# Will this change to a Trainium2 kernel pass its check?

The kernel runs 3 model parts in a row (llama1b, internvit, internlm) on the 8 cores of one Trainium2 chip. It is written with Tile and Bass and kept as a source tree under src/, which a build step joins into one file. The check builds it, runs it in the instruction-level simulator with the race detector on, and compares the outputs with a reference. The source before the change passes.

## The change

~~~diff
--- a/src/common/attention.py
+++ b/src/common/attention.py
@@ -1,19 +1,17 @@
-from src.common.arena import Banks
 from src.common.base import ACT, ALU, BF16, F32, P, X, blocks
 from src.common.flip import flip
 class Attention:
-    def __init__(self, k, prefix, heads, tiles, q, key, v, put, causal):
-        self.kit, self.prefix, self.heads, self.tiles, self.q, self.k, self.v, self.put, self.causal = k, prefix, heads, tiles, q, key, v, put, causal
-    def banks(self, s, wide, flips, av):
-        arena = self.kit.arena
-        self.s, self.flips, self.av = Banks(arena, "s", s[0], s[1], wide), Banks(arena, "pT", *flips), Banks(arena, "av", *av)
-        self.wide = wide * 512
+    def __init__(self, k, prefix, heads, tiles, q, key, v, put, causal, banks):
+        self.kit, self.prefix, self.heads, self.tiles, self.q, self.k, self.v, self.put, self.causal, self.banks = k, prefix, heads, tiles, q, key, v, put, causal, banks
+    def bank(self, item, which, shape, dtype=F32):
+        of = self.banks(item["i"])[which]
+        return self.kit.arena.bank(of[item["n"] % len(of)], shape, dtype, ("s", "pT", "av")[which])
     def keys(self, i):
         return (i + 1) * P if self.causal else self.tiles * P
     def score(self, item):
         kit, i, h = self.kit, item["i"], item["h"]
         nc, mm, c, q, keys = kit.nc, kit.nc.tensor.matmul, kit.consts, self.q(h, i), self.keys(i)
-        s, full = self.s.get([P, self.wide]), keys - P if self.causal else keys
+        s, full = self.bank(item, 0, [P, -(-keys // 512) * 512]), keys - P if self.causal else keys
         for a, n in blocks(full, 512):
             mm(s[:, a : a + n], lhsT=q, rhs=self.k(h, a, a + n), start=True, stop=True)
         if self.causal:
@@ -25,7 +23,7 @@
         nc.scalar.activation(out=item["p"][:], in_=s[:, :keys], func=ACT.Exp, bias=top, accum_out=total)
     def turn(self, item):
         kit, keys = self.kit, self.keys(item["i"])
-        ps = self.flips.get([P, keys], BF16)
+        ps = self.bank(item, 1, [P, keys], BF16)
         for a, _ in blocks(keys, P):
             flip(kit, ps[:, a : a + P], item["p"][:, a : a + P])
         item["pT"] = kit.arena.get(self.prefix + ".pT", [P, keys], BF16)
@@ -41,7 +39,7 @@
         av = item["av"][:].rearrange("p (h e) -> p h e", h=n)
         kit.nc.vector.tensor_tensor(out=item["mix"][:], in0=av, in1=stat[:, 1, :n].unsqueeze(2).to_broadcast([P, n, 64]), op=ALU.mult)
     def finish(self, item):
-        ps = self.flips.get([P, self.heads // 2, P], BF16)
+        ps = self.bank(item, 1, [P, self.heads // 2, P], BF16)
         for a in range(self.heads // 2):
             flip(self.kit, ps[:, a, :], item["mix"][:, 2 * a : 2 * a + 2, :].rearrange("p h e -> p (h e)"))
         self.put(item["i"], ps)
@@ -52,7 +50,7 @@
             if n < len(todo):
                 i, h = todo[n]
                 if h == 0:
-                    shared = dict(stat=self.kit.arena.get(self.prefix + ".stat", [P, 2, 4], F32), av=self.av.get([P, self.heads * 64]))
+                    shared = dict(stat=self.kit.arena.get(self.prefix + ".stat", [P, 2, 4], F32), av=self.bank(dict(i=i, n=i), 2, [P, self.heads * 64]))
                 items.append(dict(i=i, h=h, n=n, **shared))
                 self.score(items[n])
             if 1 <= n <= len(todo):
--- a/src/common/consts.py
+++ b/src/common/consts.py
@@ -10,7 +10,7 @@
 PLAN = [
     ("c.ident", 256, 1, "load", "end"), ("c.mask", 256, 1, "load", "l.attn1"), ("c.perm", 256, 1, "load", "l.attn0"), ("c.small", 64, 8, "load", "end"),
     ("c.bn", 48, 2, "load", "end"), ("c.rows", 256, 1, "load", "l.attn0"), ("c.vecs", 4 * N_ROWS, 1, "load", "end"), ("c.identf", 512, 1, "load", "l.attn0"),
-    ("c.onesf", 512, 1, "load", "l.attn0"), ("c.pair", 512, 1, "load", "l.up0"), ("c.pick", 2 * PICK, 1, "load", "end"), ("c.half", 32, 1, "load", "end"),
+    ("c.onesf", 512, 1, "load", "l.attn0"), ("c.pair", 512, 1, "load", "l.up0"), ("c.pick", 2 * PICK, 1, "load", "end"), ("c.half", 32, 1, "load", "end"), ("c.row", 256, 1, "load", "end"),
 ]
 class Consts:
     def __init__(self, k):
@@ -23,6 +23,9 @@
         make_identity(nc, self.identf[:])
         nc.vector.memset(self.onesf[:], 1.0)
         make_causal_mask(nc, self.mask[:], mask_val=-1e30)
+        self.first_row = arena.get("c.row", [P, P], BF16)
+        nc.vector.memset(self.first_row[:], 0.0)
+        nc.vector.memset(self.first_row[0:1, :], 1.0)
     def fetch_vectors(self, k):
         self.rows, self.at, r = k.arena.get("c.rows", [N_ROWS, P], BF16), {}, 0
         for name, n in ROWS:
--- a/src/common/stream.py
+++ b/src/common/stream.py
@@ -1,9 +1,17 @@
 from src.common.base import BF16, P
+RING = 24
+class Stream:
+    def __init__(self, tc):
+        self.tc, self.n = tc, 0
+        self.sems = [tc.alloc_semaphore(f"weights{i}") for i in range(RING)]
+    def start(self, tile, dst, src):
+        sem, self.n = self.sems[self.n % RING], self.n + 1
+        with self.tc.tile_critical(name=f"load{self.n}", done={(sem, 16): [tile]}):
+            self.tc.nc.sync.dma_start(out=dst, in_=src).then_inc(sem, 16)
 def load(k, s, loads):
     for name, buffer, source, tiles, cols, step in loads:
         w = k.arena.get(buffer, [P, tiles, cols], BF16)
         setattr(s, name, w)
         for f in range(0, tiles, step):
-            src = k.ins[source][f * P : (f + step) * P, :].rearrange("(k p) f -> p k f", p=P)
-            k.nc.sync.dma_start(out=w[:, f : f + step, :], in_=src)
+            k.stream.start(w, w[:, f : f + step, :], k.ins[source][f * P : (f + step) * P, :].rearrange("(k p) f -> p k f", p=P))
 
--- a/src/internvit/attend.py
+++ b/src/internvit/attend.py
@@ -12,19 +12,20 @@
         at += owners * w
     return out
 def start(k, s):
-    nc, arena, half = k.nc, k.arena, lambda h: slice(h * 64, h * 64 + 64)
+    nc, arena = k.nc, k.arena
     s.mixT = [arena.get("v.mixT", [P, CORES, 64], BF16) for _ in range(2)]
     s.mixA = [arena.get("v.mixA", [P, CORES, 64], BF16) for _ in range(2)]
     for mix in s.mixT:
         nc.gpsimd.memset(mix[:], 0.0)
+def run(k, s):
+    nc, half = k.nc, lambda h: slice(h * 64, h * 64 + 64)
     def put(i, ps):
         for at, width, owners, r, row in pieces(i):
             dst = s.mixT[0 if i < 2 else 1][:, r : r + owners, row : row + width]
             nc.scalar.copy(dst, ps[:, 0, at : at + owners * width].rearrange("p (r m) -> p r m", r=owners))
-    s.attention = Attention(k, "v", HEADS, TILES, lambda h, i: s.q[half(h), i * P : (i + 1) * P], lambda h, a, b: s.k[half(h), a:b], lambda h, j: s.v[:, j, half(h)], put, False)
-    s.attention.banks((0, 4), 2, (4, 1), (5, 1))
-def run(s, group):
-    return s.attention.run(range(2) if group == 0 else range(2, TILES))
+    banks = lambda i: ((0, 2), (4,), (5,))
+    q = lambda h, i: s.q[:, i * P : (i + 1) * P]
+    return Attention(k, "v", HEADS, TILES, q, lambda h, a, b: s.k[:, h, a:b], lambda h, j: s.v[:, j, half(h)], put, False, banks).run(range(TILES))
 def send(x, s, group):
     x.scatter((s.mixA[group][:], s.mixT[group][:], "R p S m -> S p R m"))
 
--- a/src/internvit/down.py
+++ b/src/internvit/down.py
@@ -1,4 +1,4 @@
-from src.common.base import ALU, BF16, P
+from src.common.base import ALU, BF16, F32, P
 from src.common.matmul import chain, links
 from src.internvit.config import D, KH, TILES
 ROWS = {1: (0, 0, 32), 2: (0, 32, 64), 3: (1, 64, 128)}
@@ -16,13 +16,15 @@
     return slice(tiles[0] - 1, tiles[-1])
 def send(x, s, tiles):
     x.scatter((s.recv[:, part(tiles), :], s.send[:, part(tiles), :], "R (S i) j f -> S (R i) j f"))
-def total(k, s, base, tiles, banks):
+def total(k, s, tiles, banks):
     nc = k.nc
     half, a, b = ROWS[tiles[0]]
     rows, at = slice(a, b), 64 * half
     for n in range(2):
         ps, cols = banks.get([P, 512]), slice(n * 512, (n + 1) * 512)
-        chain(k, ps[at : at + 64, :], ((k.consts.picker(j % 3), s.recv[:, j - 1, cols]) for j in tiles), at=at)
-        nc.vector.tensor_tensor(out=s.x1[rows, cols], in0=ps[rows, :], in1=s.ls_m[rows, cols], op=ALU.mult)
-        nc.vector.tensor_tensor(out=s.y[rows, cols], in0=s.x1[rows, cols], in1=base[rows, cols], op=ALU.add)
+        pairs = [(k.consts.picker(j % 3), s.recv[:, j - 1, cols]) for j in tiles] + [(k.consts.first_row[:, :64], s.b_down[:, cols])]
+        chain(k, ps[at : at + 64, :], pairs, at=at)
+        t = k.arena.get("v.t", [P, 512], F32)
+        nc.vector.tensor_tensor(out=t[rows, :], in0=ps[rows, :], in1=s.ls_m[rows, cols], op=ALU.mult)
+        nc.vector.tensor_tensor(out=s.y[rows, cols], in0=t[rows, :], in1=s.x1[rows, cols], op=ALU.add)
 
--- a/src/internvit/norm.py
+++ b/src/internvit/norm.py
@@ -1,5 +1,5 @@
 from src.common import norms
-from src.common.base import ALU, BF16, F32, P
+from src.common.base import BF16, P
 from src.common.flip import flip_row, put
 from src.internvit.config import COUNT, D, EPS, KD, OWN, ROW
 def half(group):
@@ -18,11 +18,4 @@
         put(k, hT[:, f, :], ps[:, f, own], vec(gain, f), vec(bias, f), "scalar" if f % 3 == 2 else "vector")
     x.gather((s.hA[group][:], hT[:], "R p k m -> S p k (R m)"))
     yield
-def base(k, buffer, src, bias, scale):
-    out = k.arena.get(buffer, [P, D], F32)
-    for group in range(2):
-        rows = half(group)
-        k.nc.gpsimd.tensor_tensor(out=out[rows, :], in0=bias[rows, :], in1=scale[rows, :], op=ALU.mult)
-        k.nc.gpsimd.tensor_tensor(out=out[rows, :], in0=out[rows, :], in1=src[rows, :], op=ALU.add)
-    return out
 
--- a/src/internvit/oproj.py
+++ b/src/internvit/oproj.py
@@ -4,12 +4,13 @@
 from src.internvit.norm import half
 def start(k, s):
     s.x1 = k.arena.get("v.x1", [P, D], F32)
-def run(k, s, group, base, bank):
+def run(k, s, group, x, bank):
     nc, rows = k.nc, half(group)
     for n in range(2):
         ps, cols = k.arena.bank(bank + n, [P, 512], name="o"), slice(n * 512, (n + 1) * 512)
-        yield from links(k, ps[rows, :], ((s.mixA[group][:, f, :], s.w_o[:, f, cols]) for f in range(KD)), at=64 * group)
+        pairs = [(s.mixA[group][:, f, :], s.w_o[:, f, cols]) for f in range(KD)] + [(k.consts.first_row[:, :64], s.b_o[:, cols])]
+        yield from links(k, ps[rows, :], pairs, at=64 * group)
         nc.vector.tensor_tensor(out=s.x1[rows, cols], in0=ps[rows, :], in1=s.ls_a[rows, cols], op=ALU.mult)
-        nc.vector.tensor_tensor(out=s.x1[rows, cols], in0=s.x1[rows, cols], in1=base[rows, cols], op=ALU.add)
+        nc.vector.tensor_tensor(out=s.x1[rows, cols], in0=s.x1[rows, cols], in1=x[rows, cols], op=ALU.add)
     yield
 
--- a/src/internvit/plan.py
+++ b/src/internvit/plan.py
@@ -2,9 +2,9 @@
 PLAN = [
     ("v.w_q", KD * 256, 1, "l.up1", "v.qkv"), ("v.w_k", KD * 256, 1, "l.up1", "v.qkv"), ("v.w_v", KD * 256, 1, "l.up1", "v.qkv"),
     ("v.w_o", KD * D * 2, 1, "l.up1", "v.oproj"), ("v.w_up", KD * HID * 2, 1, "l.down1", "v.up"), ("v.w_down", KH * D * 2, 1, "l.down1", "v.down"),
-    ("v.rows_a", D * 2, 2, "v.qkv", "v.oproj"), ("v.rows_m", D * 2, 2, "v.attn", "v.down"), ("v.b_v", 256, 1, "l.up1", "v.qkv"), ("v.base_a", D * 4, 1, "v.attn", "v.oproj"), ("v.base_m", D * 4, 1, "v.up", "v.down"),
+    ("v.rows_a", D * 2, 2, "v.qkv", "v.oproj"), ("v.rows_m", D * 2, 2, "v.attn", "v.down"), ("v.b_v", 256, 1, "l.up1", "v.qkv"), ("v.t", 2048, 2, "v.up", "v.down"),
     ("v.h", D * 2, 2, "l.up1", "v.up"), ("v.hT", KD * 96, 2, "l.up1", "v.up"), ("v.hA0", KD * 512, 1, "l.up1", "v.up"), ("v.hA1", KD * 768, 1, "l.up1", "v.up"),
-    ("v.bq", 8, 1, "l.down1", "v.qkv"), ("v.q", N * 2, 1, "l.down1", "v.attn"), ("v.k", N * 2, 1, "l.down1", "v.attn"), ("v.v", TILES * 256, 1, "l.down1", "v.attn"),
+    ("v.bq", 8, 1, "l.down1", "v.qkv"), ("v.q", N * 2, 1, "l.down1", "v.attn"), ("v.k", N * 4, 1, "l.down1", "v.attn"), ("v.v", TILES * 256, 1, "l.down1", "v.attn"),
     ("v.p", N * 2, 3, "v.attn", "v.attn"), ("v.pT", N * 2, 3, "v.attn", "v.attn"), ("v.stat", 32, 4, "v.attn", "v.attn"), ("v.mix", 256, 2, "v.attn", "v.attn"),
     ("v.mixT", 8 * 128, 2, "v.attn", "v.oproj"), ("v.mixA", 8 * 128, 2, "v.attn", "v.oproj"),
     ("v.x1", D * 4, 1, "v.attn", "v.down"), ("v.hid", KH * N * 2, 1, "v.up", "v.down"),
--- a/src/internvit/qkv.py
+++ b/src/internvit/qkv.py
@@ -3,17 +3,24 @@
 from src.internvit.config import COUNT, FIRST, GROUP_TILES, KD, N, TILES
 def start(k, s):
     arena = k.arena
-    s.q, s.k, s.v = arena.get("v.q", [P, N], BF16), arena.get("v.k", [P, N], BF16), arena.get("v.v", [P, TILES, P], BF16)
+    s.q, s.k, s.v = arena.get("v.q", [P, N], BF16), arena.get("v.k", [P, 2, N], BF16), arena.get("v.v", [P, TILES, P], BF16)
+    for h in range(2):
+        k.nc.gpsimd.memset(s.k[64 - 64 * h : 128 - 64 * h, h, :], 0.0)
     s.b_q = arena.get("v.bq", [P, 1], F32)
     k.nc.vector.tensor_scalar(out=s.b_q[:], in0=k.consts.vec("internvit_b_q"), scalar1=0.125, scalar2=None, op0=ALU.mult)
 def run(k, s, group, banks):
     nc, h, first, count = k.nc, s.hA[group], FIRST[group], COUNT[group]
-    for dst, w, scale, bias in ((s.q, s.w_q, 0.125, s.b_q[:]), (s.k, s.w_k, 1.0, k.consts.vec("internvit_b_k"))):
+    cols, every = slice(first, first + count), slice(0, P)
+    for dsts, w, scale, bias in (
+        ([(every, s.q[:, cols])], s.w_q, 0.125, s.b_q),
+        ([(rows, s.k[rows, h, cols]) for h, rows in enumerate((slice(0, 64), slice(64, P)))], s.w_k, 1.0, k.consts.vec("internvit_b_k")),
+    ):
         ps = banks.get([P, count])
         yield from links(k, ps[:], ((w[:, f, :], h[:, f, :]) for f in range(KD)))
-        nc.scalar.activation(out=dst[:, first : first + count], in_=ps[:], func=ACT.Identity, scale=scale, bias=bias)
+        for rows, dst in dsts:
+            nc.scalar.activation(out=dst, in_=ps[rows, :], func=ACT.Identity, scale=scale, bias=bias[rows, :])
     for t in range(GROUP_TILES[group]):
         ps = banks.get([P, P])
-        yield from links(k, ps[:], ((h[:, f, t * P : (t + 1) * P], s.w_v[:, f, :]) for f in range(KD)))
-        nc.vector.tensor_tensor(out=s.v[:, first // P + t, :], in0=ps[:], in1=s.b_v[:], op=ALU.add)
+        yield from links(k, ps[:], [(h[:, f, t * P : (t + 1) * P], s.w_v[:, f, :]) for f in range(KD)] + [(k.consts.first_row[:], s.b_v[:])])
+        nc.vector.tensor_copy(s.v[:, first // P + t, :], ps[:])
 
--- a/src/llama1b/attend.py
+++ b/src/llama1b/attend.py
@@ -3,24 +3,20 @@
 from src.common.base import BF16, CORES, P
 from src.llama1b.config import HALF, HEADS, TILES
 def start(k, s):
-    nc, arena, half = k.nc, k.arena, lambda h: slice(h % 2 * 64, h % 2 * 64 + 64)
+    nc, arena = k.nc, k.arena
     s.mixT = [arena.get("l.mixT", [P, 2, HALF], BF16) for _ in range(2)]
     s.mixO = [arena.get("l.mixO", [P, 2, CORES, owners.FOLD], BF16) for _ in range(2)]
     for mix in s.mixO:
         nc.gpsimd.memset(mix[:, :, :, owners.OWN :], 0.0)
+def run(k, s):
+    nc = k.nc
     def put(i, ps):
         dst = owners.tile_view(s.mixT[i // 3][:], 3)
         for a in range(2):
             nc.scalar.copy(dst[:, a, i % 3], ps[:, a, :].rearrange("p (r i) -> p r i", i=owners.RUN))
-    s.attention = Attention(
-        k, "l", HEADS, TILES, lambda h, i: s.q[i // 3][half(h), h // 2, i % 3 * P : (i % 3 + 1) * P], lambda h, a, b: s.k[half(h), a:b], lambda h, j: s.v[:, j, :], put, True
-    )
-def run(s, half):
-    if half == 0:
-        s.attention.banks((0, 2), 1, (2, 2), (4, 1))
-    else:
-        s.attention.banks((0, 4), 2, (4, 1), (5, 1))
-    return s.attention.run(range(3 * half, 3 * half + 3))
+    banks = lambda i: ((0, 2), (1, 3) if i < 4 else (4,), (4,) if i < 3 else (5,))
+    q = lambda h, i: s.q[i // 3][:, h // 2, i % 3 * P : (i % 3 + 1) * P]
+    return Attention(k, "l", HEADS, TILES, q, lambda h, a, b: s.k[:, h % 2, a:b], lambda h, j: s.v[:, j, :], put, True, banks).run(range(TILES))
 def dst(s, half):
     return s.mixO[half][:, :, :, : owners.OWN]
 def send(x, s, half):
--- a/src/llama1b/load.py
+++ b/src/llama1b/load.py
@@ -7,13 +7,15 @@
     nc, arena = k.nc, k.arena
     s.x = [arena.get("l.x", [P, D], BF16) for _ in range(TILES)]
     for t in range(3):
-        nc.sync.dma_start(out=s.x[t][:], in_=k.ins["llama1b_x"][t * P : (t + 1) * P, :])
+        fetch_tile(k, s, t)
     raw, s.g_a = arena.get("l.g_raw", [P, KD], BF16), arena.get("l.g_a", [P, KD], F32)
     nc.scalar.dma_start(out=raw[:], in_=k.ins["llama1b_g_a"].rearrange("(p k) -> p k", k=KD))
     nc.vector.tensor_copy(s.g_a[:], raw[:])
 def fetch_rest(k, s):
     for t in range(3, TILES):
-        k.nc.sync.dma_start(out=s.x[t][:], in_=k.ins["llama1b_x"][t * P : (t + 1) * P, :])
+        fetch_tile(k, s, t)
+def fetch_tile(k, s, t):
+    k.stream.start(s.x[t], s.x[t][:], k.ins["llama1b_x"][t * P : (t + 1) * P, :])
 def run(k, s):
     nc, arena = k.nc, k.arena
     banks, s.r = Banks(arena, "flip", 0, 5), arena.get("l.r", [P, 2, 8], F32)
--- a/src/llama1b/plan.py
+++ b/src/llama1b/plan.py
@@ -7,7 +7,7 @@
     ("l.xT0", KD * HALF * 2, 1, "load", "l.qkv"), ("l.xT1", KD * HALF * 2, 1, "load", "l.attn0"), ("l.diag", 512, 2, "load", "l.attn0"),
     ("l.trig", TILES * 64, 2, "load", "load"), ("l.trig4", TILES * 256, 2, "load", "load"), ("l.trigT", T * 2, 2, "load", "l.attn0"), ("l.trigR", HALF * 4, 2, "load", "l.attn0"),
     ("l.qb", HALF * 2, 2, "l.qkv", "l.attn0"), ("l.rot", HALF * 4, 4, "l.qkv", "l.attn0"),
-    ("l.q", 2 * HALF * 2, 2, "l.qkv", "l.attn1"), ("l.k", T * 2, 1, "l.qkv", "l.attn1"), ("l.v", TILES * 128, 1, "l.qkv", "l.attn1"),
+    ("l.q", 2 * HALF * 2, 2, "l.qkv", "l.attn1"), ("l.k", T * 4, 1, "l.qkv", "l.attn1"), ("l.v", TILES * 128, 1, "l.qkv", "l.attn1"),
     ("l.p", T * 2, 3, "l.attn0", "l.attn1"), ("l.pT", T * 2, 3, "l.attn0", "l.attn1"), ("l.stat", 32, 4, "l.attn0", "l.attn1"), ("l.mix", 512, 2, "l.attn0", "l.attn1"),
     ("l.mixT", 2 * HALF * 2, 2, "l.attn0", "l.attn1"), ("l.mixO", 2 * 8 * 64 * 2, 2, "l.attn0", "l.up0"), ("l.res", WIDE * 2, 2, "l.attn0", "l.up0"),
     ("l.x1", WIDE * 4, 2, "l.attn1", "v.oproj"), ("l.g_m", WIDE * 2, 2, "l.attn0", "l.up0"), ("l.h", WIDE * 2, 1, "l.attn1", "l.up0"), ("l.hT", KD * 48 * 2, 2, "l.attn1", "l.up0"),
--- a/src/llama1b/qkv.py
+++ b/src/llama1b/qkv.py
@@ -6,14 +6,17 @@
 def start(k, s):
     arena = k.arena
     s.q = [arena.get("l.q", [P, 2, HALF], BF16) for _ in range(2)]
-    s.k, s.v = arena.get("l.k", [P, T], BF16), arena.get("l.v", [P, TILES, 64], BF16)
+    s.k, s.v = arena.get("l.k", [P, 2, T], BF16), arena.get("l.v", [P, TILES, 64], BF16)
+    for h in range(2):
+        k.nc.gpsimd.memset(s.k[64 - 64 * h : 128 - 64 * h, h, :], 0.0)
     s.w_kk = arena.get("l.w_kk", [P, KD, 2, 64], BF16)
     k.nc.vector.tensor_copy(s.w_kk[:], s.w_k[:].unsqueeze(2).to_broadcast([P, KD, 2, 64]))
 def run(k, s, c, banks):
     nc, acc, swaps = k.nc, Banks(k.arena, "qkv", banks, 2), Banks(k.arena, "swap", banks + 2, 1)
     tables = rope.scaled(k, s, c)
-    parts = [(s.k[:, c * HALF : (c + 1) * HALF], lambda f: s.w_kk[:, f].rearrange("p a e -> p (a e)"), 1.0)]
-    parts += [(s.q[c][:, a, :], lambda f, a=a: s.w_q[:, f, a * P : (a + 1) * P], 0.125) for a in range(2)]
+    heads = [slice(0, 64), slice(64, P)]
+    parts = [([(rows, s.k[rows, h, c * HALF : (c + 1) * HALF]) for h, rows in enumerate(heads)], lambda f: s.w_kk[:, f].rearrange("p a e -> p (a e)"), 1.0)]
+    parts += [([(slice(0, P), s.q[c][:, a, :])], lambda f, a=a: s.w_q[:, f, a * P : (a + 1) * P], 0.125) for a in range(2)]
     open_turn = None
     for dst, w, scale in parts:
         ps = acc.get([P, HALF])
--- a/src/llama1b/rope.py
+++ b/src/llama1b/rope.py
@@ -5,7 +5,7 @@
     s.trig_raw = []
     for name in ("llama1b_cos", "llama1b_sin"):
         raw = k.arena.get("l.trig", [P, TILES, 32], BF16)
-        k.nc.scalar.dma_start(out=raw[:], in_=k.ins[name].rearrange("(t p) e -> p t e", p=P))
+        k.nc.scalar.dma_start(out=raw[:], in_=k.ins[name].rearrange("(p t) e -> p t e", t=TILES))
         s.trig_raw.append(raw)
 def tables(k, s):
     nc, arena, s.trig = k.nc, k.arena, []
@@ -15,7 +15,7 @@
         ps, flat = arena.bank(5 + n, [P, T], BF16, "trig"), arena.get("l.trigT", [P, T], BF16)
         for t in range(TILES):
             flip(k, ps[:, t * P : (t + 1) * P], four[:, t].rearrange("p a e -> p (a e)"))
-        nc.vector.tensor_copy(flat[:], ps[:])
+        nc.vector.tensor_copy(flat[:].rearrange("p (c t) -> p t c", t=TILES), ps[:].rearrange("p (t c) -> p t c", t=TILES))
         s.trig.append(flat)
     s.perm = arena.get("c.perm", [P, P], BF16)
     ident, view = (x[:].rearrange("p (h s e) -> p h s e", h=2, s=2) for x in (k.consts.ident, s.perm))
@@ -38,10 +38,11 @@
     k.nc.scalar.mul(flat[:], src, scale)
     k.nc.tensor.matmul(ps, lhsT=s.perm[:], rhs=flat[:], start=True, stop=True)
     return flat
-def turn(k, tables, dst, flat, ps):
+def turn(k, tables, dsts, flat, ps):
     (cos, sin), shape = tables, [P, HALF]
     a, b = k.arena.get("l.rot", shape, F32), k.arena.get("l.rot", shape, F32)
     k.nc.vector.tensor_tensor(out=a[:], in0=flat[:], in1=cos[:], op=ALU.mult)
     k.nc.vector.tensor_tensor(out=b[:], in0=ps, in1=sin[:], op=ALU.mult)
-    k.nc.vector.tensor_tensor(out=dst, in0=a[:], in1=b[:], op=ALU.add)
+    for rows, dst in dsts:
+        k.nc.vector.tensor_tensor(out=dst, in0=a[rows, :], in1=b[rows, :], op=ALU.add)
 
--- a/src/llama1b/weights.py
+++ b/src/llama1b/weights.py
@@ -4,7 +4,7 @@
 def qkv(k, s):
     for name, cols in (("w_k", 64), ("w_q", COLS), ("w_v", 64)):
         w = k.arena.get("l." + name, [P, KD, cols], BF16)
-        k.nc.sync.dma_start(out=w[:], in_=k.ins["llama1b_" + name].rearrange("(p k) f -> p k f", k=KD))
+        k.stream.start(w, w[:], k.ins["llama1b_" + name].rearrange("(p k) f -> p k f", k=KD))
         setattr(s, name, w)
 def o_and_up(k, s):
     stream.load(k, s, [("w_o", "l.w_o", "llama1b_w_o", KD, D, 2), ("w_gate", "l.w_gate", "llama1b_w_gate", KD, HID, 4), ("w_up", "l.w_up", "llama1b_w_up", KD, HID, 4)])
--- a/src/schedule.py
+++ b/src/schedule.py
@@ -5,6 +5,7 @@
 from src.common.arena import Arena, Banks
 from src.common.base import BF16, P
 from src.common.exchange import opened
+from src.common.stream import Stream
 from src.common.order import advance, drain, weave
 from src.internlm import down as m_down
 from src.internlm import norm as m_norm
@@ -23,7 +24,7 @@
 from src.llama1b import attend, down, load, oproj, plan, qkv, rope, up, weights
 from src.llama1b.config import WIDE, place
 ORDER = "load l.qkv l.attn0 l.attn1 l.up0 l.down0 l.up1 l.down1 v.qkv v.attn v.oproj v.up v.down m.up m.down end".split()
-IN_ORDER = {mybir.EngineType.PE, mybir.EngineType.Activation, mybir.EngineType.DVE, mybir.EngineType.Pool}
+IN_ORDER = {mybir.EngineType.PE, mybir.EngineType.Activation, mybir.EngineType.DVE, mybir.EngineType.Pool, mybir.EngineType.SP}
 def llama_attention(k, s):
     enter, s.hA, s.hid, s.x1, s.recv, s.send = k.arena.enter, [], [], [], {}, {}
     load.fetch(k, s)
@@ -40,15 +41,16 @@
     enter("l.attn0")
     weights.o_and_up(k, s)
     oproj.residual(k, s)
+    k.consts.vectors(k, 3)
     attend.start(k, s)
-    k.consts.vectors(k, 3)
+    attention = attend.run(k, s)
     with opened(k, [attend.dst(s, 0)]) as x:
-        weave(attend.run(s, 0), qkv.run(k, s, 1, 5), 6)
+        weave(attention, qkv.run(k, s, 1, 5), 8, 0, 12)
+        enter("l.attn1")
+        advance(attention, 3)
         attend.send(x, s, 0)
-    enter("l.attn1")
-    attention = attend.run(s, 1)
     with opened(k, oproj.landing(k, s, 0), 4) as x:
-        weave(attention, oproj.run(k, s, 0, x, 6), 4, 2, 11)
+        weave(attention, oproj.run(k, s, 0, x, 6), 5, 3, 11)
     with opened(k, [attend.dst(s, 1)]) as x:
         drain(attention)
         attend.send(x, s, 1)
@@ -101,13 +103,12 @@
     v_weights.rows(k, v, "v.rows_m", ("b_down", "ls_m"))
     v_attend.start(k, v)
     v_oproj.start(k, v)
-    base = v_norm.base(k, "v.base_a", x0, v.b_o, v.ls_a)
+    attention = v_attend.run(k, v)
     with opened(k, [v.mixA[0][:]]) as x:
-        drain(v_attend.run(v, 0))
+        advance(attention, 7)
         v_attend.send(x, v, 0)
-    attention = v_attend.run(v, 1)
     with opened(k, v_norm.landing(k, v, 0)) as x:
-        weave(attention, v_oproj.run(k, v, 0, base, 6), 3, 3, 9)
+        weave(attention, v_oproj.run(k, v, 0, x0, 6), 6, 3, 6)
         drain(v_norm.run(k, v, 0, v.x1, "internvit_g_m", "internvit_b_m", 6, x))
     with opened(k, [v.mixA[1][:]]) as x:
         drain(attention)
@@ -116,13 +117,12 @@
     m_weights.down(k, m)
     for half in range(2):
         down.total(k, s, half, 1, Banks(k.arena, "total", 0, 2))
-    drain(v_oproj.run(k, v, 1, base, 6))
+    drain(v_oproj.run(k, v, 1, x0, 6))
 def internvit_mlp(k, s, v, m):
     enter = k.arena.enter
     enter("v.up")
     v.hid = k.arena.get("v.hid", [P, KH, N], BF16)
     v_down.start(k, v)
-    base = v_norm.base(k, "v.base_m", v.x1, v.b_down, v.ls_m)
     banks, sums = Banks(k.arena, "up", 0, 4), Banks(k.arena, "sum", 4, 2)
     with opened(k, v_norm.landing(k, v, 1)) as x:
         weave(v_up.run(k, v, 0, banks), v_norm.run(k, v, 1, v.x1, "internvit_g_m", "internvit_b_m", 6, x), 0.15)
@@ -131,34 +131,34 @@
         v_down.send(x, v, [1])
     drain(v_up.run(k, v, 1, banks))
     with opened(k, m_norm.landing(k, m)) as x:
-        v_down.total(k, v, base, [1], sums)
+        v_down.total(k, v, [1], sums)
         weave(v_down.share(k, v, [2, 3, 4, 5], banks), m_norm.rows(k, m, v.y[:32, :], 6, x), 0.2)
     enter("v.down")
     m_norm.gain(k, m)
     with opened(k, [v.recv[:, 1:5, :]]) as x:
         v_down.send(x, v, [2, 3, 4, 5])
-    return base, sums
-def finish(k, s, v, m, base, sums):
+    return sums
+def finish(k, s, v, m, sums):
     y0, y1 = collect.Collector(k, "y0_whole", k.outs[0]), collect.Collector(k, "y1_whole", k.outs[1])
     y0.send([(s.y[b], place(h, b) * 64, 3 * h, 3, slice(b * WIDE, (b + 1) * WIDE)) for b in range(2) for h in range(2)])
-    y0.store()
-    v_down.total(k, v, base, [2], sums)
-    v_down.total(k, v, base, [3, 4, 5], sums)
+    v_down.total(k, v, [2], sums)
+    v_down.total(k, v, [3, 4, 5], sums)
     y1.send([(v.y, 16, 0, 2, slice(0, 1024)), (v.y, 64, 2, 3, slice(0, 1024))])
-    y1.store()
     k.arena.enter("m.up")
     drain(m_up.run(k, m))
+    y0.store()
+    y1.store()
     m_down.residual(k, m, y1.whole)
     k.arena.enter("m.down")
     m_down.run(k, m)
 def run(tc, ins, outs):
     with ExitStack() as stack:
-        k = SimpleNamespace(tc=tc, nc=tc.nc, ins=ins, outs=outs, exchanges=0)
+        k = SimpleNamespace(tc=tc, nc=tc.nc, ins=ins, outs=outs, exchanges=0, stream=Stream(tc))
         k.arena = Arena(tc, stack, consts.PLAN + plan.PLAN + v_plan.PLAN + m_plan.PLAN, ORDER)
         stack.enter_context(tc.manual_schedule(engines=IN_ORDER))
         s, v, m = SimpleNamespace(), SimpleNamespace(hA={}), SimpleNamespace()
         llama_attention(k, s)
         llama_mlp(k, s, v, m)
         internvit_attention(k, s, v, m)
-        finish(k, s, v, m, *internvit_mlp(k, s, v, m))
+        finish(k, s, v, m, internvit_mlp(k, s, v, m))
 
~~~

## Review

The diff replaces the Banks rotation in Attention with explicit banks chosen per item by self.banks(i)[which] and n modulo the tuple length. This first look at src/common/attention.py, the first hunk's file, asks which item numbers and index values reach score, turn and finish, and what the run loop keeps live.

~~~text
$ cat -n src/common/attention.py | sed -n '1,75p'
1	from src.common.arena import Banks
2	from src.common.base import ACT, ALU, BF16, F32, P, X, blocks
3	from src.common.flip import flip
4	class Attention:
5	    def __init__(self, k, prefix, heads, tiles, q, key, v, put, causal):
6	        self.kit, self.prefix, self.heads, self.tiles, self.q, self.k, self.v, self.put, self.causal = k, prefix, heads, tiles, q, key, v, put, causal
7	    def banks(self, s, wide, flips, av):
8	        arena = self.kit.arena
9	        self.s, self.flips, self.av = Banks(arena, "s", s[0], s[1], wide), Banks(arena, "pT", *flips), Banks(arena, "av", *av)
10	        self.wide = wide * 512
11	    def keys(self, i):
12	        return (i + 1) * P if self.causal else self.tiles * P
13	    def score(self, item):
14	        kit, i, h = self.kit, item["i"], item["h"]
15	        nc, mm, c, q, keys = kit.nc, kit.nc.tensor.matmul, kit.consts, self.q(h, i), self.keys(i)
16	        s, full = self.s.get([P, self.wide]), keys - P if self.causal else keys
17	        for a, n in blocks(full, 512):
18	            mm(s[:, a : a + n], lhsT=q, rhs=self.k(h, a, a + n), start=True, stop=True)
19	        if self.causal:
20	            mm(s[:, full:keys], lhsT=q, rhs=self.k(h, full, keys), start=True, stop=False)
21	            mm(s[:, full:keys], lhsT=c.ident[:], rhs=c.mask[:], start=False, stop=True)
22	        top, total = item["stat"][:, 0, h : h + 1], item["stat"][:, 1, h : h + 1]
23	        nc.vector.tensor_reduce(out=top, in_=s[:, :keys], op=ALU.max, axis=X, negate=True)
24	        item["p"] = kit.arena.get(self.prefix + ".p", [P, keys], BF16)
25	        nc.scalar.activation(out=item["p"][:], in_=s[:, :keys], func=ACT.Exp, bias=top, accum_out=total)
26	    def turn(self, item):
27	        kit, keys = self.kit, self.keys(item["i"])
28	        ps = self.flips.get([P, keys], BF16)
29	        for a, _ in blocks(keys, P):
30	            flip(kit, ps[:, a : a + P], item["p"][:, a : a + P])
31	        item["pT"] = kit.arena.get(self.prefix + ".pT", [P, keys], BF16)
32	        (kit.nc.scalar.copy if item["n"] % 5 == 4 else kit.nc.vector.tensor_copy)(item["pT"][:], ps[:])
33	    def product(self, item):
34	        h, n = item["h"], self.keys(item["i"]) // P
35	        for j in range(n):
36	            self.kit.nc.tensor.matmul(item["av"][:, h * 64 : h * 64 + 64], lhsT=item["pT"][:, j * P : (j + 1) * P], rhs=self.v(h, j), start=j == 0, stop=j == n - 1)
37	    def divide(self, item):
38	        kit, n, stat = self.kit, self.heads, item["stat"]
39	        kit.nc.vector.reciprocal(stat[:, 1, :n], stat[:, 1, :n])
40	        item["mix"] = kit.arena.get(self.prefix + ".mix", [P, n, 64], BF16)
41	        av = item["av"][:].rearrange("p (h e) -> p h e", h=n)
42	        kit.nc.vector.tensor_tensor(out=item["mix"][:], in0=av, in1=stat[:, 1, :n].unsqueeze(2).to_broadcast([P, n, 64]), op=ALU.mult)
43	    def finish(self, item):
44	        ps = self.flips.get([P, self.heads // 2, P], BF16)
45	        for a in range(self.heads // 2):
46	            flip(self.kit, ps[:, a, :], item["mix"][:, 2 * a : 2 * a + 2, :].rearrange("p h e -> p (h e)"))
47	        self.put(item["i"], ps)
48	    def run(self, tiles):
49	        todo, items = [(i, h) for i in tiles for h in range(self.heads)], []
50	        last = lambda n: 0 <= n < len(todo) and todo[n][1] == self.heads - 1
51	        for n in range(len(todo) + 4):
52	            if n < len(todo):
53	                i, h = todo[n]
54	                if h == 0:
55	                    shared = dict(stat=self.kit.arena.get(self.prefix + ".stat", [P, 2, 4], F32), av=self.av.get([P, self.heads * 64]))
56	                items.append(dict(i=i, h=h, n=n, **shared))
57	                self.score(items[n])
58	            if 1 <= n <= len(todo):
59	                self.turn(items[n - 1])
60	            if 2 <= n < len(todo) + 2:
61	                self.product(items[n - 2])
62	            if last(n - 2):
63	                self.divide(items[n - 2])
64	            if last(n - 3):
65	                self.finish(items[n - 3])
66	            yield
~~~

Items are numbered n = heads*i + h for tiles from 0; turn runs one step behind score, product and divide two, finish three. The diff now calls arena.bank directly. This look at src/common/arena.py asks whether bank orders a new tile after the former tiles in the same bank, and how get places SBUF bytes.

~~~text
$ cat -n src/common/arena.py | sed -n '1,80p'
1	from random import Random
2	from src.common.base import F32, size_of
3	LIMIT = 207 * 1024
4	ALIGN = 64
5	BANK = 2048
6	def up(n):
7	    return -(-n // ALIGN) * ALIGN
8	def fit(rows, at):
9	    placed, where, top = [], {}, 0
10	    for name, size, copies, first, last in rows:
11	        total, a, b = up(size) * copies, at[first], at[last]
12	        offset = 0
13	        for lo, hi in sorted((o, o + n) for o, n, c, d in placed if not (d < a or b < c)):
14	            if offset + total <= lo:
15	                break
16	            offset = max(offset, hi)
17	        placed.append((offset, total, a, b))
18	        where[name] = (offset, up(size), copies)
19	        top = max(top, offset + total)
20	    return where, top
21	def pack(rows, order):
22	    at = {stage: i for i, stage in enumerate(order)}
23	    dice = Random(1)
24	    for n in range(2000):
25	        key = lambda r: -up(r[1]) * r[2] * (1 if n == 0 else dice.uniform(0.4, 1) * (1 + n % 3 * (at[r[4]] - at[r[3]])))
26	        where, top = fit(sorted(rows, key=key), at)
27	        if top <= LIMIT:
28	            return where
29	    live = {s: sum(up(r[1]) * r[2] for r in rows if at[r[3]] <= at[s] <= at[r[4]]) for s in order}
30	    raise AssertionError(f"the buffers do not fit; bytes live in each stage: {live}")
31	class Arena:
32	    def __init__(self, tc, stack, rows, order):
33	        self.where, self.order, self.now = pack(rows, order), order, 0
34	        self.life = {name: (order.index(first), order.index(last)) for name, _, _, first, last in rows}
35	        self.sbuf = stack.enter_context(tc.sbuf_pool(name="arena", bufs=1))
36	        self.psum = stack.enter_context(tc.psum_pool(name="banks", bufs=1))
37	        self.turn = {}
38	    def enter(self, stage):
39	        self.now = self.order.index(stage)
40	    def get(self, name, shape, dtype):
41	        first, last = self.life[name]
42	        assert first <= self.now <= last, f"{name} in stage {self.order[self.now]}"
43	        offset, size, copies = self.where[name]
44	        n = self.turn[name] = self.turn.get(name, -1) + 1
45	        free = size_of(dtype)
46	        for d in shape[1:]:
47	            free *= d
48	        assert free <= size, f"{name}: {free} > {size} bytes"
49	        return self.sbuf.tile(list(shape), dtype, offset=offset + n % copies * size, name=name.replace(".", "_"))
50	    def bank(self, first, shape, dtype=F32, name="bank"):
51	        return self.psum.tile(list(shape), dtype, offset=first * BANK, name=name)
52	class Banks:
53	    def __init__(self, arena, name, first, count, width=1):
54	        self.arena, self.name, self.width = arena, name, width
55	        self.starts, self.n = list(range(first, first + count, width)), 0
56	    def get(self, shape, dtype=F32):
57	        start = self.starts[self.n % len(self.starts)]
58	        self.n += 1
59	        return self.arena.bank(start, shape, dtype, self.name)
~~~

arena.bank and Banks.get both end in psum.tile at offset first*2048, so explicit banks keep that library path. Open hazards: PSUM banks shared in llama, the new 24-semaphore ring in Stream, SP made in-order, dropped row preconditions for bias matmuls, and weave counts. The ring in the diff comes next: where do docs describe tile_critical, its done counts and manual_schedule?

~~~text
$ grep -rnE 'tile_critical|def manual_schedule|done_sems|alloc_semaphore' docs
(library or docs, not printed)
~~~

The previous search through docs is made from the Stream hunk, as this one is. The question here is which files in src already use tile_critical, stream.load, semaphores or the sync queue, so that the ring's length can be compared with the number of loads and the in-order SP engine's contents can be listed.

~~~text
$ grep -rnE 'tile_critical|stream\.|\.sync\.|alloc_semaphore|wait_ge|SemaphoreRange|_sem' src
src/internvit/weights.py:5:    stream.load(k, s, [(n, "v." + n, "internvit_" + n, KD, P, KD) for n in ("w_q", "w_k", "w_v")] + [("w_o", "v.w_o", "internvit_w_o", KD, D, 4)])
src/internvit/weights.py:7:    stream.load(k, s, [("w_up", "v.w_up", "internvit_w_up", KD, HID, KD), ("w_down", "v.w_down", "internvit_w_down", KH, D, KH)])
src/internlm/down.py:8:    k.nc.sync.dma_start(out=s.x[:], in_=y1[:N, :], cond=k.nc.sync.partition_id() == 0)
src/internlm/down.py:28:    nc.sync.dma_start(out=k.outs[2][:, :], in_=y[:])
src/internlm/weights.py:4:    stream.load(k, s, [("w_gate", "m.w_gate", "internlm_w_gate", KD, HID, 4), ("w_up", "m.w_up", "internlm_w_up", KD, HID, 4)])
src/internlm/weights.py:6:    stream.load(k, s, [("w_down", "m.w_down", "internlm_w_down", KH, D, 2)])
src/common/stream.py:8:            k.nc.sync.dma_start(out=w[:, f : f + step, :], in_=src)
src/common/collect.py:15:        with tc.collective(replica_groups=GROUP, shared_outs=[whole], sems=1, stream="out", alternate_barrier_sems=True) as handle:
src/common/collect.py:22:                    handle.remote_dma(dst, tile[row : row + count * RUN, :], remote_sem=handle.sems[0], pid=first % CORES, routing_id=arm.pa.rid, dma_engine_mask=mask)
src/common/collect.py:28:        nc.sync.dma_start(out=self.out[:, :], in_=self.whole[:, :], cond=nc.sync.partition_id() == 0)
src/common/exchange.py:10:            total += self.handle.remote_dma_broadcast_einops(dst, src, remote_sem=sem, **{word: pattern})
src/llama1b/weights.py:7:        k.nc.sync.dma_start(out=w[:], in_=k.ins["llama1b_" + name].rearrange("(p k) f -> p k f", k=KD))
src/llama1b/weights.py:10:    stream.load(k, s, [("w_o", "l.w_o", "llama1b_w_o", KD, D, 2), ("w_gate", "l.w_gate", "llama1b_w_gate", KD, HID, 4), ("w_up", "l.w_up", "llama1b_w_up", KD, HID, 4)])
src/llama1b/weights.py:12:    stream.load(k, s, [("w_down", "l.w_down", "llama1b_w_down", KH, D, 2)])
src/llama1b/load.py:10:        nc.sync.dma_start(out=s.x[t][:], in_=k.ins["llama1b_x"][t * P : (t + 1) * P, :])
src/llama1b/load.py:16:        k.nc.sync.dma_start(out=s.x[t][:], in_=k.ins["llama1b_x"][t * P : (t + 1) * P, :])
~~~

In docs, 02-tile.md lines 86-173 were pointed to for critical sections; src shows the sync queue also carries the store in collect.py:28, the read of y1 in internlm/down.py:8 and its output in line 28. What does that page require of a done semaphore reused by later sections, and of one tile listed by several sections?

~~~text
$ cat -n docs/trainium-docs/programming-models/02-tile.md | sed -n '78,157p'
(library or docs, not printed)
~~~

The page's earlier search also pointed to the rules up to line 173 of 02-tile.md, and the ring of the Stream hunk falls under them. What limits stand there on reusing a done semaphore, on sections without drains, and on engines kept in order by manual_schedule, which the diff extends by SP?

~~~text
$ cat -n docs/trainium-docs/programming-models/02-tile.md | sed -n '158,225p'
(library or docs, not printed)
~~~

Dependencies aside, the schedule hunks change the interleaving of attention with the other work and the order of the stores. What do src/schedule.py lines 25 to 100 place before and after the changed weave, advance and enter calls, and at which banks?

~~~text
$ cat -n src/schedule.py | sed -n '25,104p'
25	ORDER = "load l.qkv l.attn0 l.attn1 l.up0 l.down0 l.up1 l.down1 v.qkv v.attn v.oproj v.up v.down m.up m.down end".split()
26	IN_ORDER = {mybir.EngineType.PE, mybir.EngineType.Activation, mybir.EngineType.DVE, mybir.EngineType.Pool}
27	def llama_attention(k, s):
28	    enter, s.hA, s.hid, s.x1, s.recv, s.send = k.arena.enter, [], [], [], {}, {}
29	    load.fetch(k, s)
30	    weights.qkv(k, s)
31	    load.fetch_rest(k, s)
32	    rope.fetch(k, s)
33	    k.consts = consts.Consts(k)
34	    k.consts.fetch_vectors(k)
35	    drain(load.run(k, s))
36	    rope.tables(k, s)
37	    enter("l.qkv")
38	    qkv.start(k, s)
39	    drain(qkv.run(k, s, 0, 0))
40	    enter("l.attn0")
41	    weights.o_and_up(k, s)
42	    oproj.residual(k, s)
43	    attend.start(k, s)
44	    k.consts.vectors(k, 3)
45	    with opened(k, [attend.dst(s, 0)]) as x:
46	        weave(attend.run(s, 0), qkv.run(k, s, 1, 5), 6)
47	        attend.send(x, s, 0)
48	    enter("l.attn1")
49	    attention = attend.run(s, 1)
50	    with opened(k, oproj.landing(k, s, 0), 4) as x:
51	        weave(attention, oproj.run(k, s, 0, x, 6), 4, 2, 11)
52	    with opened(k, [attend.dst(s, 1)]) as x:
53	        drain(attention)
54	        attend.send(x, s, 1)
55	def llama_mlp(k, s, v, m):
56	    enter = k.arena.enter
57	    enter("l.up0")
58	    ups = up.run(k, s, 0)
59	    with opened(k, oproj.landing(k, s, 1), 4) as x:
60	        o = oproj.run(k, s, 1, x, 6)
61	        advance(o, 32)
62	        weave(ups, o, 0.1, 0, 60)
63	    enter("l.down0")
64	    weights.down(k, s)
65	    with opened(k, down.landing(k, s, 0, 0)) as x:
66	        drain(ups, down.share(k, s, 0, 0, Banks(k.arena, "y", 0, 4)))
67	        down.send(x, s, 0, 0)
68	    enter("l.up1")
69	    v_weights.attention(k, v)
70	    v_weights.b_v(k, v)
71	    s.y = [k.arena.get("l.y", [P, WIDE], BF16) for _ in range(2)]
72	    ups = up.run(k, s, 1)
73	    advance(ups, 80)
74	    with opened(k, v_norm.landing(k, v, 0)) as x:
75	        down.total(k, s, 0, 0, Banks(k.arena, "total", 6, 2))
76	        weave(ups, v_norm.run(k, v, 0, s.y[0], "internvit_g_a", "internvit_b_a", 6, x), 0.1, 0, 60)
77	    drain(ups)
78	    enter("l.down1")
79	    v_weights.mlp(k, v)
80	    m_weights.up(k, m)
81	    v_qkv.start(k, v)
82	    banks = Banks(k.arena, "y", 0, 4)
83	    with opened(k, down.landing(k, s, 1, 0)) as x:
84	        drain(down.share(k, s, 1, 0, banks))
85	        down.send(x, s, 1, 0)
86	    drain(down.share(k, s, 0, 1, banks))
87	    down.total(k, s, 1, 0, Banks(k.arena, "total", 4, 2))
88	    with opened(k, v_norm.landing(k, v, 1)) as x:
89	        weave(down.share(k, s, 1, 1, banks), v_norm.run(k, v, 1, s.y[0], "internvit_g_a", "internvit_b_a", 6, x), 0.15)
90	    banks = Banks(k.arena, "vqkv", 0, 4)
91	    for half in range(2):
92	        with opened(k, down.landing(k, s, half, 1)) as x:
93	            down.send(x, s, half, 1)
94	    drain(v_qkv.run(k, v, 0, banks))
95	    enter("v.qkv")
96	    v_weights.rows(k, v, "v.rows_a", ("b_o", "ls_a"))
97	    drain(v_qkv.run(k, v, 1, banks))
98	def internvit_attention(k, s, v, m):
99	    enter, x0 = k.arena.enter, s.y[0]
100	    enter("v.attn")
101	    v_weights.rows(k, v, "v.rows_m", ("b_down", "ls_m"))
102	    v_attend.start(k, v)
103	    v_oproj.start(k, v)
104	    base = v_norm.base(k, "v.base_a", x0, v.b_o, v.ls_a)
~~~

The page counts done values from each section's entry and makes an increment wait for the previous section's count; with SP in order, an SP instruction that waits for its data also delays the SP work written behind it. finish() now delays y0.store past y1.send. In src/common/collect.py, who increments handle.sems[0], who waits, and does store() or send() carry the wait?

~~~text
$ cat -n src/common/collect.py | sed -n '1,40p'
1	from concourse import mybir
2	from concourse.replica_groups import get_dma_mask_from_physical, logical_to_physical_core_id
3	from src.common.base import BF16, CORES, GROUP
4	from src.common.owners import RUN
5	def route(base, rank):
6	    first = logical_to_physical_core_id(base)
7	    return get_dma_mask_from_physical(logical_to_physical_core_id(base + rank), first), first
8	class Collector:
9	    def __init__(self, k, name, out):
10	        self.k, self.out, self.tiles = k, out, out.shape[0] // 128
11	        self.whole = k.nc.dram_tensor(name, list(out.shape), BF16)
12	    def send(self, parts):
13	        k, tc, whole = self.k, self.k.tc, self.whole[:, :]
14	        view = whole.rearrange("(j r i) f -> r j i f", j=self.tiles, r=CORES)
15	        with tc.collective(replica_groups=GROUP, shared_outs=[whole], sems=1, stream="out", alternate_barrier_sems=True) as handle:
16	            for arm in tc.SwitchCoreId([mybir.EngineType.Pool], n=128):
17	                rank = arm.logical % CORES
18	                base = arm.logical - rank
19	                mask, first = route(base, rank)
20	                for tile, row, token_tile, count, cols in parts:
21	                    dst = view[rank, token_tile : token_tile + count, :, cols]
22	                    handle.remote_dma(dst, tile[row : row + count * RUN, :], remote_sem=handle.sems[0], pid=first % CORES, routing_id=arm.pa.rid, dma_engine_mask=mask)
23	                if rank == 0:
24	                    arrivals = sum(route(base, r)[0].bit_count() for r in range(CORES))
25	                    handle.wait_inc(handle.sems[0], arrivals * len(parts), acquire=[whole])
26	    def store(self):
27	        nc = self.k.nc
28	        nc.sync.dma_start(out=self.out[:, :], in_=self.whole[:, :], cond=nc.sync.partition_id() == 0)
~~~

The same hunk set turns the biases b_v, b_o and b_down into matmul right-hand sides over 128 partitions. The load() hunk and the earlier grep lead to src/internvit/weights.py. Does each bias tile hold finite written data on every partition, and are the queues for them ordered?

~~~text
$ cat -n src/internvit/weights.py | sed -n '1,30p'
1	from src.common import stream
2	from src.common.base import BF16, P
3	from src.internvit.config import D, HID, KD, KH
4	def attention(k, s):
5	    stream.load(k, s, [(n, "v." + n, "internvit_" + n, KD, P, KD) for n in ("w_q", "w_k", "w_v")] + [("w_o", "v.w_o", "internvit_w_o", KD, D, 4)])
6	def mlp(k, s):
7	    stream.load(k, s, [("w_up", "v.w_up", "internvit_w_up", KD, HID, KD), ("w_down", "v.w_down", "internvit_w_down", KH, D, KH)])
8	def rows(k, s, buffer, names):
9	    for name in names:
10	        row = k.arena.get(buffer, [P, D], BF16)
11	        k.nc.scalar.dma_start(out=row[:], in_=k.ins["internvit_" + name][:].partition_broadcast(P))
12	        setattr(s, name, row)
13	def b_v(k, s):
14	    s.b_v = k.arena.get("v.b_v", [P, P], BF16)
15	    k.nc.scalar.dma_start(out=s.b_v[:], in_=k.ins["internvit_b_v"][:].partition_broadcast(P))
~~~

The schedule hunk replaces weave(attend.run(s, 0), qkv.run(k, s, 1, 5), 6) by a weave with 8, 0, 12, and attention item 12 is the first of tile 3, which reads s.q[1] and new keys. What do the arguments of weave in src/common/order.py mean, and can attention pass step 12 before qkv ends?

~~~text
$ cat -n src/common/order.py | sed -n '1,40p'
1	def drain(*stages):
2	    for stage in stages:
3	        for _ in stage:
4	            pass
5	def advance(stage, steps):
6	    for _ in range(steps):
7	        next(stage, None)
8	def weave(main, side, rate, skip=0, steps=10**6):
9	    due = 0.0
10	    for n in range(steps):
11	        if next(main, main) is main:
12	            break
13	        due += rate if n >= skip else 0
14	        while due >= 1:
15	            due -= 1
16	            next(side, None)
17	    drain(side)
~~~

For the second side of that order, and for the changed signature of rope.turn (dsts as row and destination pairs), src/llama1b/qkv.py decides. Which banks does qkv.run hold, how is dst handed to rope.turn, and when are the second half's q, k and v written?

~~~text
$ cat -n src/llama1b/qkv.py | sed -n '1,45p'
1	from src.common.arena import Banks
2	from src.common.base import ACT, BF16, P
3	from src.common.matmul import links
4	from src.llama1b import rope
5	from src.llama1b.config import HALF, KD, T, TILES
6	def start(k, s):
7	    arena = k.arena
8	    s.q = [arena.get("l.q", [P, 2, HALF], BF16) for _ in range(2)]
9	    s.k, s.v = arena.get("l.k", [P, T], BF16), arena.get("l.v", [P, TILES, 64], BF16)
10	    s.w_kk = arena.get("l.w_kk", [P, KD, 2, 64], BF16)
11	    k.nc.vector.tensor_copy(s.w_kk[:], s.w_k[:].unsqueeze(2).to_broadcast([P, KD, 2, 64]))
12	def run(k, s, c, banks):
13	    nc, acc, swaps = k.nc, Banks(k.arena, "qkv", banks, 2), Banks(k.arena, "swap", banks + 2, 1)
14	    tables = rope.scaled(k, s, c)
15	    parts = [(s.k[:, c * HALF : (c + 1) * HALF], lambda f: s.w_kk[:, f].rearrange("p a e -> p (a e)"), 1.0)]
16	    parts += [(s.q[c][:, a, :], lambda f, a=a: s.w_q[:, f, a * P : (a + 1) * P], 0.125) for a in range(2)]
17	    open_turn = None
18	    for dst, w, scale in parts:
19	        ps = acc.get([P, HALF])
20	        for f in range(KD):
21	            nc.tensor.matmul(ps[:], lhsT=w(f), rhs=s.xT[c][:, f, :], start=f == 0, stop=f == KD - 1)
22	            if f == 3 and open_turn:
23	                open_turn()
24	            yield
25	        open_turn = turn_later(k, s, tables, dst, ps, scale, swaps)
26	    for i in range(3):
27	        t, ps = 3 * c + i, acc.get([P, 64])
28	        for n, _ in enumerate(links(k, ps[:], ((s.xT[c][:, f, i * P : (i + 1) * P], s.w_v[:, f, :]) for f in range(KD)))):
29	            if i == 0 and n == 7:
30	                open_turn()
31	            yield
32	        nc.scalar.activation(out=s.v[:, t, :], in_=ps[:], func=ACT.Copy, scale=s.r[:, 1, t : t + 1])
33	def turn_later(k, s, tables, dst, ps, scale, swaps):
34	    def go():
35	        swapped = swaps.get([P, HALF])
36	        rope.turn(k, tables, dst, rope.swap(k, s, ps[:], scale, swapped[:]), swapped[:])
37	    return go
~~~

order.py:8-17 stops attention after steps 0 to 11 and then drains qkv, whose writes at c=1 thus precede item 12; collect.py:25 puts the wait in send, and rows are broadcast to P partitions. Still open is SBUF: x0 = s.y[0] is now read by the oproj for internvit. What sizes and lives do the PLAN rows give, l.y included?

~~~text
$ grep -rnE '^    \("[clvm]\.|^(D|KD|HID|KH|T|N|WIDE|HALF|TILES|COLS|N_ROWS|PICK)\b.*=' src
src/internvit/config.py:3:D = 1024
src/internvit/config.py:4:TILES = 5
src/internvit/config.py:5:N = TILES * 128
src/internvit/config.py:8:KD = D // 128
src/internvit/config.py:10:HID = 512
src/internvit/config.py:11:KH = HID // 128
src/internvit/plan.py:3:    ("v.w_q", KD * 256, 1, "l.up1", "v.qkv"), ("v.w_k", KD * 256, 1, "l.up1", "v.qkv"), ("v.w_v", KD * 256, 1, "l.up1", "v.qkv"),
src/internvit/plan.py:4:    ("v.w_o", KD * D * 2, 1, "l.up1", "v.oproj"), ("v.w_up", KD * HID * 2, 1, "l.down1", "v.up"), ("v.w_down", KH * D * 2, 1, "l.down1", "v.down"),
src/internvit/plan.py:5:    ("v.rows_a", D * 2, 2, "v.qkv", "v.oproj"), ("v.rows_m", D * 2, 2, "v.attn", "v.down"), ("v.b_v", 256, 1, "l.up1", "v.qkv"), ("v.base_a", D * 4, 1, "v.attn", "v.oproj"), ("v.base_m", D * 4, 1, "v.up", "v.down"),
src/internvit/plan.py:6:    ("v.h", D * 2, 2, "l.up1", "v.up"), ("v.hT", KD * 96, 2, "l.up1", "v.up"), ("v.hA0", KD * 512, 1, "l.up1", "v.up"), ("v.hA1", KD * 768, 1, "l.up1", "v.up"),
src/internvit/plan.py:7:    ("v.bq", 8, 1, "l.down1", "v.qkv"), ("v.q", N * 2, 1, "l.down1", "v.attn"), ("v.k", N * 2, 1, "l.down1", "v.attn"), ("v.v", TILES * 256, 1, "l.down1", "v.attn"),
src/internvit/plan.py:8:    ("v.p", N * 2, 3, "v.attn", "v.attn"), ("v.pT", N * 2, 3, "v.attn", "v.attn"), ("v.stat", 32, 4, "v.attn", "v.attn"), ("v.mix", 256, 2, "v.attn", "v.attn"),
src/internvit/plan.py:9:    ("v.mixT", 8 * 128, 2, "v.attn", "v.oproj"), ("v.mixA", 8 * 128, 2, "v.attn", "v.oproj"),
src/internvit/plan.py:10:    ("v.x1", D * 4, 1, "v.attn", "v.down"), ("v.hid", KH * N * 2, 1, "v.up", "v.down"),
src/internvit/plan.py:11:    ("v.send", TILES * D * 2, 1, "v.up", "v.down"), ("v.recv", TILES * D * 2, 1, "v.up", "v.down"), ("v.y", D * 2, 1, "v.up", "end"),
src/internlm/config.py:3:N, D = 96, 2048
src/internlm/config.py:4:KD = D // 128
src/internlm/config.py:5:HID = 1024
src/internlm/config.py:6:KH = HID // 128
src/internlm/config.py:7:COLS = 256
src/internlm/plan.py:3:    ("m.w_gate", KD * HID * 2, 1, "l.down1", "m.up"), ("m.w_up", KD * HID * 2, 1, "l.down1", "m.up"), ("m.w_down", KH * D * 2, 1, "v.oproj", "m.down"),
src/internlm/plan.py:4:    ("m.h", 2048, 1, "v.up", "v.down"), ("m.junk", 2048, 1, "v.up", "v.down"), ("m.own", 8 * 32, 1, "v.up", "v.down"),
src/internlm/plan.py:5:    ("m.all", 8 * 256, 1, "v.up", "v.down"), ("m.hT", KD * 192, 1, "v.down", "m.up"),
src/internlm/plan.py:6:    ("m.g", HID * 4, 1, "m.up", "m.up"), ("m.hid", HID * 2, 1, "m.up", "m.up"), ("m.hidT", KH * 192, 1, "m.up", "m.down"),
src/internlm/plan.py:7:    ("m.send", D * 2, 1, "m.down", "m.down"), ("m.recv", 8 * 512, 1, "m.down", "m.down"), ("m.sum", 1024, 1, "m.down", "m.down"),
src/internlm/plan.py:8:    ("m.total", D * 4, 1, "m.down", "m.down"), ("m.x", D, 1, "m.up", "m.down"), ("m.y", D * 2, 1, "m.down", "m.down"),
src/common/consts.py:8:N_ROWS = sum(n for _, n in ROWS)
src/common/consts.py:9:PICK = 2 * OWN + RUN + FOLD - OWN
src/common/consts.py:11:    ("c.ident", 256, 1, "load", "end"), ("c.mask", 256, 1, "load", "l.attn1"), ("c.perm", 256, 1, "load", "l.attn0"), ("c.small", 64, 8, "load", "end"),
src/common/consts.py:12:    ("c.bn", 48, 2, "load", "end"), ("c.rows", 256, 1, "load", "l.attn0"), ("c.vecs", 4 * N_ROWS, 1, "load", "end"), ("c.identf", 512, 1, "load", "l.attn0"),
src/common/consts.py:13:    ("c.onesf", 512, 1, "load", "l.attn0"), ("c.pair", 512, 1, "load", "l.up0"), ("c.pick", 2 * PICK, 1, "load", "end"), ("c.half", 32, 1, "load", "end"),
src/llama1b/config.py:3:T, D = 768, 2048
src/llama1b/config.py:4:TILES = T // 128
src/llama1b/config.py:5:KD = D // 128
src/llama1b/config.py:7:COLS = 256
src/llama1b/config.py:8:HID = 1024
src/llama1b/config.py:9:KH = HID // 128
src/llama1b/config.py:10:HALF = 384
src/llama1b/config.py:11:WIDE = 1024
src/llama1b/plan.py:3:    ("l.w_q", KD * COLS * 2, 1, "load", "l.attn0"), ("l.w_k", KD * 128, 1, "load", "l.qkv"), ("l.w_kk", KD * 256, 1, "l.qkv", "l.attn0"), ("l.w_v", KD * 128, 1, "load", "l.attn0"),
(53 lines in all)
~~~

The grep gives v.rows_a until v.oproj, v.rows_m until v.down, v.x1 until v.down and v.b_v until v.qkv, which cover the new bias reads and the residual read of x1. The l.y row was not among the printed lines, and whether pack still fits was not worked out. The question left for the check is whether the build, the race detector and the comparison accept the change.

## Verdict

1. Attention chooses PSUM banks by item. Llama scores at i=4 take banks 0-1 or 2-3, where turns had banks 1 and 3. score(17) follows turn(15) in bank 3, and finish(15) at step 18 follows its readers at step 17. arena.py:50-51 keeps these as pool tiles, so Tile likely orders them; av in bank 4 ends at step 13, before turn(16) at step 17.
2. weave (order.py:8-17) runs steps 0 to 11, then drains qkv. Item 12, the first reader of s.q[1], follows; advance by 3 reaches step 14, which finishes tile 2 before send. Internvit needs step 6, and advance by 7 gives it.
3. Stream reuses 24 semaphores. 02-tile.md counts values from section entry and holds an increment until the previous count is complete; one engine issues the loads and each lists its tile.
4. In-order SP issues its work in the order written. y0.store follows both sends, and the wait_inc with acquire at collect.py:25 lies in send.
5. Zeroed key halves cancel the other head. Bias rows are broadcast to all P partitions, so first_row adds each bias once; the rope permutation restores token order.
6. Lives at internvit/plan.py:5 and 10 cover the biases and x1. Open: the l.y life, though finish still sends s.y later, and the packing with larger l.k and v.k and the new v.t and c.row against the removed bases. It likely fits.

Forecast: passes.

## The check

~~~text
tile_stack_llama1b_internvit_internlm.py: 39 modules, 1106 lines
Relative error of output 0 in the simulator: 4.107e-03
Relative error of output 1 in the simulator: 5.170e-03
Relative error of output 2 in the simulator: 6.528e-03
1 passed
~~~

## What the pass rests on

The check passed. Packing fits, and the open question on l.y and space is settled in outcome by the passing run. The candidate guard is advance(attention, 3), which carries attention through step 14 before the first half is sent. In src/llama1b/attend.py, which engine writes s.mixT[0] in put, and which reads of it does send issue?

~~~text
$ cat -n src/llama1b/attend.py | sed -n '1,40p'
1	from src.common import owners
2	from src.common.attention import Attention
3	from src.common.base import BF16, CORES, P
4	from src.llama1b.config import HALF, HEADS, TILES
5	def start(k, s):
6	    nc, arena = k.nc, k.arena
7	    s.mixT = [arena.get("l.mixT", [P, 2, HALF], BF16) for _ in range(2)]
8	    s.mixO = [arena.get("l.mixO", [P, 2, CORES, owners.FOLD], BF16) for _ in range(2)]
9	    for mix in s.mixO:
10	        nc.gpsimd.memset(mix[:, :, :, owners.OWN :], 0.0)
11	def run(k, s):
12	    nc = k.nc
13	    def put(i, ps):
14	        dst = owners.tile_view(s.mixT[i // 3][:], 3)
15	        for a in range(2):
16	            nc.scalar.copy(dst[:, a, i % 3], ps[:, a, :].rearrange("p (r i) -> p r i", i=owners.RUN))
17	    banks = lambda i: ((0, 2), (1, 3) if i < 4 else (4,), (4,) if i < 3 else (5,))
18	    q = lambda h, i: s.q[i // 3][:, h // 2, i % 3 * P : (i % 3 + 1) * P]
19	    return Attention(k, "l", HEADS, TILES, q, lambda h, a, b: s.k[:, h % 2, a:b], lambda h, j: s.v[:, j, :], put, True, banks).run(range(TILES))
20	def dst(s, half):
21	    return s.mixO[half][:, :, :, : owners.OWN]
22	def send(x, s, half):
23	    x.scatter((dst(s, half), s.mixT[half][:], "R p a (S m) -> S p a R m"))
~~~

The preceding read is about who writes and reads s.mixT[0]. For the exact text and place of the guard in the changed kernel, src/schedule.py is read next: which calls stand between the weave with qkv.run and the send of half 0?

~~~text
$ cat -n src/schedule.py | sed -n '40,58p'
40	    drain(qkv.run(k, s, 0, 0))
41	    enter("l.attn0")
42	    weights.o_and_up(k, s)
43	    oproj.residual(k, s)
44	    k.consts.vectors(k, 3)
45	    attend.start(k, s)
46	    attention = attend.run(k, s)
47	    with opened(k, [attend.dst(s, 0)]) as x:
48	        weave(attention, qkv.run(k, s, 1, 5), 8, 0, 12)
49	        enter("l.attn1")
50	        advance(attention, 3)
51	        attend.send(x, s, 0)
52	    with opened(k, oproj.landing(k, s, 0), 4) as x:
53	        weave(attention, oproj.run(k, s, 0, x, 6), 5, 3, 11)
54	    with opened(k, [attend.dst(s, 1)]) as x:
55	        drain(attention)
56	        attend.send(x, s, 1)
57	def llama_mlp(k, s, v, m):
58	    enter = k.arena.enter
~~~

attend.py:13-16 showed scalar.copy writing s.mixT[i // 3] in put, and line 23 showed send scattering the whole of s.mixT[half]. schedule.py:48-51 showed twelve woven steps, three advanced steps, then the send. Will advancing by two, which stops before the finish of tile 2, make that scatter read unwritten bytes?

The count 3 in advance(attention, 3), src/schedule.py:50, places finish for tile 2 ahead of the scatter of s.mixT[0]. Its last item is 11, and finish runs when n - 3 = 11, at step 14. The weave covers steps 0 to 11; three more reach step 14, two reach step 13. With two, the copies of put(2) are written after attend.send, so Tile can order them only as later writes. The scatter should read the third of s.mixT[0] for tile 2 before anything has written it through that tensor.

~~~diff
--- a/src/schedule.py
+++ b/src/schedule.py
@@ -47,7 +47,7 @@
     with opened(k, [attend.dst(s, 0)]) as x:
         weave(attention, qkv.run(k, s, 1, 5), 8, 0, 12)
         enter("l.attn1")
-        advance(attention, 3)
+        advance(attention, 2)
         attend.send(x, s, 0)
     with opened(k, oproj.landing(k, s, 0), 4) as x:
         weave(attention, oproj.run(k, s, 0, x, 6), 5, 3, 11)
~~~

Bad read: the build likely succeeds, and the simulator stops at the scatter of l_mixT for half 0 with an uninitialized or potentially conflicting read of the columns of tile 2, before any output is compared.

~~~text
tile_stack_llama1b_internvit_internlm.py: 39 modules, 1106 lines
E   concourse.bass_interp.WorkerFailure: Worker process crashed during simulation: 4 (exit code 1), 6 (exit code 1), 7 (exit code 1), 8 (exit code 1)
E   Worker 4 raised RuntimeError: Attempt to read data for sbuf tensor l_mixT_640 (id: 70) accessed memory that's partially uninitialized [len(self.mem_ids) = 296]
E   caused by RuntimeError: in instruction I-1008: OpDebugInfo(OpDebugInfoData { op_name: None, tensorizer_id: None, filename: Some("tile_stack_llama1b_internvit_internlm.py"), lineno: Some(86), bass_funcname: Some("common_exchange__Exchange._send"), kernel_name: Some("test_tile_stack_llama1b_internvit_internlm:timed_kernel"), 
E   (The other workers' errors are in this exception's `raised`, and on stderr.)
1 failed
~~~

## Why

In src/schedule.py one llama attention generator now serves both halves. The weave runs its steps 0 to 11, and advance(attention, 3) adds steps 12 to 14. Step 14 calls finish for item 11, so put copies tile 2 into s.mixT[0] before attend.send scatters it. With advance(attention, 2), worker 4 stopped in Exchange._send, reading the partially uninitialized tensor l_mixT_640. That run bears out this order alone. The passing run shows that the PSUM bank choice, the 24 semaphores of Stream, in-order SP and the SBUF packing held together, but no run isolates any of them. In the source before the change and in the version that passed, the copies of all three tiles of the first half were written before its send; with tile 2's copies written after the send, the run failed with a read of uninitialized bytes.

Read before the verdict: src/common/attention.py:1-75, src/common/arena.py:1-80, docs/trainium-docs/programming-models/02-tile.md:78-157, docs/trainium-docs/programming-models/02-tile.md:158-225, src/schedule.py:25-104, src/common/collect.py:1-40, src/internvit/weights.py:1-30, src/common/order.py:1-40, src/llama1b/qkv.py:1-45.
